# Will this change to a Trainium2 kernel pass its check?

The kernel runs 3 model parts in a row (bitnet, griffin, tinyllama) on the 8 cores of one Trainium2 chip. It is written with Tile and Bass and kept as a source tree under src/, which a build step joins into one file. The check builds it, runs it in the instruction-level simulator with the race detector on, and compares the outputs with a reference. The source before the change passes.

## The change

~~~diff
--- a/src/bitnet/down.py
+++ b/src/bitnet/down.py
@@ -1,29 +1,34 @@
-from src.bitnet.blocks import halves, hid_landing, mine, parts, size, tail_landing
+from src.bitnet.blocks import hid_landing, mine, parts, size, tail_landing
 from src.bitnet.config import FF_BLOCKS, TOKENS
 from src.common.dims import ALU, CORES, P
 from src.common.matmul import Turns, accumulate
-def group(k, g, ready=lambda: None):
+def pieces(k, g, ready=lambda: None):
     nc, ar, n = k.nc, k.ar, size(g)
     x2, y = parts(ar.sb("b_x2"), g), parts(ar.sb("b_y"), g)
     hid, tail = hid_landing(k, g), tail_landing(k, g)
-    h, ht = ar.sb("b_hidh")[:, :, :, halves(g)], ar.sb("b_hidth")[:, :, halves(g)]
     inner = [slice(i * n, (i + 1) * n) for i in range(FF_BLOCKS)]
-    for i, at in enumerate(inner):
-        nc.vector.tensor_copy(h[:, i], hid[:, :, at][:, :, mine(k, n)])
-    nc.vector.tensor_copy(ht, tail[:, :, mine(k, n)])
-    for j in range(3):
-        if j == 2:
-            pairs = [(ar.sb("b_wdx")[:, r, i, :], h[:, i, r, :]) for i in range(FF_BLOCKS) for r in range(CORES)]
-            pairs += [(ar.sb("b_wdtx")[:, r, :], ht[:, r, :]) for r in range(CORES)]
-        else:
-            cols = slice(j * P, j * P + P)
-            pairs = [(ar.sb("b_wd")[:, r, i, cols], hid[:, r, at]) for i, at in enumerate(inner) for r in range(CORES)]
-            pairs += [(ar.sb("b_wdt")[:, r, cols], tail[:, r, :]) for r in range(CORES)]
-        ps = ar.bank("b_down", j, (P, n if j < 2 else n // 2), k.f32)
+    def halved():
+        h, ht = ar.sb(f"b_hidh{g}"), ar.sb(f"b_hidth{g}")
+        for i, at in enumerate(inner):
+            nc.vector.tensor_copy(h[:, i], hid[:, :, at][:, :, mine(k, n)])
+        nc.vector.tensor_copy(ht[:], tail[:, :, mine(k, n)])
+        out = [(ar.sb("b_wdx")[:, r, i, :], h[:, i, r, :]) for i in range(FF_BLOCKS) for r in range(CORES)]
+        return out + [(ar.sb("b_wdtx")[:, r, :], ht[:, r, :]) for r in range(CORES)]
+    def full(j):
+        cols = slice(j * P, j * P + P)
+        out = [(ar.sb("b_wd")[:, r, i, cols], hid[:, r, at]) for i, at in enumerate(inner) for r in range(CORES)]
+        return out + [(ar.sb("b_wdt")[:, r, cols], tail[:, r, :]) for r in range(CORES)]
+    def block(j):
+        pairs = halved() if j == 2 else full(j)
+        ps = ar.bank("b_down2" if g == 2 else "b_down", j, (P, n if j < 2 else n // 2), k.f32)
         accumulate(nc, ps[:], pairs)
         nc.vector.tensor_tensor(y[j], ps[:], x2[j], ALU.add)
         if j == 1:
             ready()
+    return [lambda j=j: block(j) for j in range(3)]
+def group(k, g, ready=lambda: None):
+    for piece in pieces(k, g, ready):
+        piece()
 def rows(k):
     ar = k.ar
     turns = Turns(k.nc, ar, "b_rows")
--- a/src/bitnet/plan.py
+++ b/src/bitnet/plan.py
@@ -1,7 +1,7 @@
 from src.bitnet.config import CHUNKS, D, FF_BLOCKS, FF_OWN, FF_TAIL, HALF_T, KV_OWN, OWN, PIECES, RUN, T, TOKENS
 from src.common.arena import Item
 from src.common.dims import BF, CORES, F32, P
-from src.common.stages import B_ATTN, B_DOWN, B_IN, B_KV, B_OUT, B_Q, B_UP, G_OUT, LOAD, T_OUT
+from src.common.stages import B_ATTN, B_DOWN, B_IN, B_KV, B_OUT, B_Q, B_UP, G_GATE, G_OUT, LOAD, T_OUT
 ITEMS = [
     *(Item(f"b_x{b}_{i}", (m, s.stop - s.start), BF, LOAD, B_IN) for b, (_, m) in enumerate(TOKENS) for i, s in enumerate(PIECES)),
     Item("b_junk", (P, 3, D), BF, B_IN, B_IN),
@@ -26,14 +26,14 @@
     Item("b_wqx", (P, CHUNKS, P), BF, LOAD, B_ATTN),
     Item("b_wo", (P, CHUNKS, 256), BF, LOAD, B_OUT),
     Item("b_wox", (P, CHUNKS, P), BF, LOAD, B_OUT),
-    Item("b_wgu0", (P, 8, 2 * FF_OWN), BF, LOAD, B_UP),
-    Item("b_wgu1", (P, 8, 2 * FF_OWN), BF, LOAD, B_UP),
-    Item("b_wgu2", (P, 4, 2 * FF_OWN), BF, LOAD, B_UP),
-    Item("b_wgut", (P, CHUNKS, P), BF, B_ATTN, B_UP),
-    Item("b_wd", (P, CORES, FF_BLOCKS, 256), BF, B_Q, B_DOWN),
-    Item("b_wdx", (P, CORES, FF_BLOCKS, P), BF, B_OUT, B_DOWN),
-    Item("b_wdt", (FF_TAIL, CORES, 256), BF, B_Q, B_DOWN),
-    Item("b_wdtx", (FF_TAIL, CORES, P), BF, B_OUT, B_DOWN),
+    Item("b_wgu0", (P, 8, 2 * FF_OWN), BF, LOAD, G_GATE),
+    Item("b_wgu1", (P, 8, 2 * FF_OWN), BF, LOAD, G_GATE),
+    Item("b_wgu2", (P, 4, 2 * FF_OWN), BF, LOAD, G_GATE),
+    Item("b_wgut", (P, CHUNKS, P), BF, B_ATTN, G_GATE),
+    Item("b_wd", (P, CORES, FF_BLOCKS, 256), BF, B_Q, G_OUT),
+    Item("b_wdx", (P, CORES, FF_BLOCKS, P), BF, B_OUT, G_OUT),
+    Item("b_wdt", (FF_TAIL, CORES, 256), BF, B_Q, G_OUT),
+    Item("b_wdtx", (FF_TAIL, CORES, P), BF, B_OUT, G_OUT),
     Item("b_krot", (P, 3, 2, P), BF, B_Q, B_Q),
     Item("b_ktmp", (P, 3, 4, 2, 64), BF, B_Q, B_Q),
     Item("b_kT", (P, 2, T), BF, B_Q, B_ATTN),
@@ -46,16 +46,16 @@
     Item("b_soft", (P, 4), F32, B_ATTN, B_ATTN, 6),
     Item("b_mix", (P, OWN), BF, B_ATTN, B_OUT),
     Item("b_mixh", (P, CHUNKS, HALF_T), BF, B_OUT, B_OUT),
-    Item("b_hidh", (P, FF_BLOCKS, CORES, HALF_T), BF, B_UP, B_DOWN),
-    Item("b_hidth", (FF_TAIL, CORES, HALF_T), BF, B_UP, B_DOWN),
-    Item("b_x2", (P, OWN), F32, B_OUT, B_DOWN),
+    *(Item(f"b_hidh{g}", (P, FF_BLOCKS, CORES, n // 2), BF, B_DOWN, G_OUT if g == 2 else B_DOWN) for g, (_, n) in enumerate(TOKENS)),
+    *(Item(f"b_hidth{g}", (FF_TAIL, CORES, n // 2), BF, B_DOWN, G_OUT if g == 2 else B_DOWN) for g, (_, n) in enumerate(TOKENS)),
+    Item("b_x2", (P, OWN), F32, B_OUT, G_OUT),
     Item("b_x2g", (P, OWN), BF, B_OUT, B_UP),
     Item("b_sq", (P, OWN), BF, B_OUT, B_UP),
     Item("b_part", (1, T), F32, B_OUT, B_UP),
-    *(Item(f"b_rstd2_{g}", (P, n), F32, B_UP, B_UP) for g, (_, n) in enumerate(TOKENS)),
-    Item("b_act", (P, 3, P), F32, B_UP, B_UP, 3),
-    *(Item(f"b_hid{g}", (P, FF_BLOCKS * n), BF, B_UP, B_DOWN) for g, (_, n) in enumerate(TOKENS)),
-    *(Item(f"b_hidt{g}", (FF_TAIL, n), BF, B_UP, B_DOWN) for g, (_, n) in enumerate(TOKENS)),
+    *(Item(f"b_rstd2_{g}", (P, n), F32, B_UP, G_GATE if g == 2 else B_UP) for g, (_, n) in enumerate(TOKENS)),
+    Item("b_act", (P, 3, P), F32, B_UP, G_GATE, 3),
+    *(Item(f"b_hid{g}", (P, FF_BLOCKS * n), BF, B_UP, G_OUT if g == 2 else B_DOWN) for g, (_, n) in enumerate(TOKENS)),
+    *(Item(f"b_hidt{g}", (FF_TAIL, n), BF, B_UP, G_OUT if g == 2 else B_DOWN) for g, (_, n) in enumerate(TOKENS)),
     Item("b_y", (P, OWN), BF, B_UP, G_OUT),
     Item("b_yrow", (P, 3, 256), BF, B_DOWN, T_OUT),
     Item("b_yrowx", (64, 3, P), BF, B_DOWN, T_OUT),
@@ -63,6 +63,7 @@
 BANKS = {
     "b_x": (0, 1, 2, 3), "b_stat": (4,), "b_tables": (5, 6), "b_kv": (7, 0, 1), "b_q": (2, 3, 7),
     "b_s": (0, 1), "b_turn": (2, 3), "b_mix": (4,),
-    "b_out": (6, 7, 5), "b_up": (0, 1, 2, 3, 6, 7), "b_tail": (5,), "b_down": (6, 7, 4), "b_rows": (4, 5),
+    "b_out": (6, 7, 5), "b_up": (0, 1, 2, 3, 6, 7), "b_tail": (5,), "b_down": (6, 7, 4),
+    "b_up2": (0, 1, 6, 7, 2, 3), "b_down2": (0, 7, 4), "b_rows": (4, 5),
 }
 
--- a/src/bitnet/up.py
+++ b/src/bitnet/up.py
@@ -20,28 +20,33 @@
     for i in range(2):
         src = k.ar.sb(f"b_wgu{part}")[:, :, i * FF_OWN + FF_BLOCKS * P : (i + 1) * FF_OWN]
         k.nc.vector.tensor_copy(k.ar.sb("b_wgut")[:, chunks, 64 * i : 64 * i + FF_TAIL], src)
-def group(k, g, between=lambda: None):
-    nc, ar, n, held = k.nc, k.ar, size(g), None
+def pieces(k, g, between=lambda: None, early=False):
+    nc, ar, n, held = k.nc, k.ar, size(g), {}
     acts = moving(x2_landing(k, g), g)
-    for j in range(FF_BLOCKS):
-        ps = [ar.bank("b_up", 2 * (FF_BLOCKS * g + j) + i, (P, n), k.f32) for i in range(2)]
+    def block(j):
+        ps = held[j] = [ar.bank("b_up2" if early else "b_up", 2 * j + i, (P, n), k.f32) for i in range(2)]
         for i in range(2):
             accumulate(nc, ps[i][:], [(weight(k, c, i * FF_OWN + j * P), a) for c, a in acts])
             if (j, i) == (0, 0):
                 between()
-        if j == 0:
+        if j == 0 and not early:
             rstd_sum(k, g)
-            held = ps
-            continue
-        if j == 1:
+            return
+        if j == 1 and not early:
             rstd_spread(k, g)
-            leave(k, g, 0, held)
+            leave(k, g, 0, held[0])
         leave(k, g, j, ps)
-    k.marks[f"hid_{g}"] = k.ex.gather(hid_landing(k, g), ar.sb(f"b_hid{g}")[:])
-    ps, tail = ar.bank("b_tail", 0, (P, n), k.f32), ar.sb(f"b_hidt{g}")
-    accumulate(nc, ps[:], [(ar.sb("b_wgut")[:, c, :], a) for c, a in acts])
-    square_relu(k, g, tail, tail[:], ps, ps, FF_TAIL, 64)
-    k.ex.gather(tail_landing(k, g), tail[:])
+        if j == FF_BLOCKS - 1:
+            k.marks[f"hid_{g}"] = k.ex.gather(hid_landing(k, g), ar.sb(f"b_hid{g}")[:])
+    def tail():
+        ps, out = ar.bank("b_tail", 0, (P, n), k.f32), ar.sb(f"b_hidt{g}")
+        accumulate(nc, ps[:], [(ar.sb("b_wgut")[:, c, :], a) for c, a in acts])
+        square_relu(k, g, out, out[:], ps, ps, FF_TAIL, 64)
+        k.ex.gather(tail_landing(k, g), out[:])
+    return [lambda j=j: block(j) for j in range(FF_BLOCKS)] + [tail]
+def group(k, g, between=lambda: None):
+    for piece in pieces(k, g, between):
+        piece()
 def leave(k, g, j, ps):
     hid = k.ar.sb(f"b_hid{g}")
     square_relu(k, g, hid, hid[:, j * size(g) : (j + 1) * size(g)], ps[0], ps[1], P)
--- a/src/griffin/down.py
+++ b/src/griffin/down.py
@@ -3,7 +3,7 @@
 from src.griffin.config import FF_BLOCKS, OWN_H, T, TH, slot, tokens
 from src.griffin.up import hidden
 def landing(k, h):
-    return k.ex.view("ex_a", OWN_H, 4096 + h * CORES * OWN_H)
+    return k.ex.view("ex_a", OWN_H, h * CORES * OWN_H)
 def project(k, h):
     nc, ar = k.nc, k.ar
     hid, mine = ar.sb(f"g_hid{h}"), ar.sb(f"g_part{h}")
--- a/src/griffin/gates.py
+++ b/src/griffin/gates.py
@@ -1,6 +1,8 @@
-from src.common.dims import ACT, ALU
-from src.griffin.config import OWN, TH, slot, tokens
-from src.griffin.proj import landed, sums
+from src.common.dims import ACT, ALU, CORES
+from src.griffin.config import OWN_H, TH, slot, tokens
+from src.griffin.proj import landed, sums, u_landing
+def landing(k, h):
+    return k.ex.view("ex_a", OWN_H, h * CORES * OWN_H)
 def run(k, h):
     ar, got = k.ar, {}
     tiles = [ar.next("g_gate") for _ in range(2)]
@@ -9,7 +11,7 @@
         if i % 2:
             gates(k, h, i // 2, tiles[i // 2], got[i - 1], ps)
     blocks = [(ar.sb(w), j) for j in range(2) for w in ("g_wr", "g_wi")]
-    sums(k, f"g_gates{h}", blocks, landed(k.ex.view("ex_b", OWN, 4096), h), leave)
+    sums(k, f"g_gates{h}", blocks, landed(u_landing(k, h)), leave)
     for j in range(2):
         k.nc.scalar.activation(tiles[j][:, 3, :], tiles[j][:, 3, :], ACT.Sqrt, bias=1.0)
         scan(k, h, j, tiles[j])
@@ -34,5 +36,5 @@
     mine = ar.sb("g_mix")[:, slot(h)]
     nc.vector.tensor_tensor(mine[:, j * TH : (j + 1) * TH], trail[:, tokens(h)], ar.sb("g_side")[:, j, tokens(h)], ALU.mult)
     if j == 1:
-        k.marks[f"g_{h}"] = k.ex.gather(k.ex.view("ex_a", OWN)[:, :, slot(h)], mine)
+        k.marks[f"g_{h}"] = k.ex.gather(landing(k, h), mine)
 
--- a/src/griffin/out.py
+++ b/src/griffin/out.py
@@ -1,7 +1,8 @@
 from src.bitnet.blocks import parts
 from src.common import norms
 from src.common.dims import ACT, ALU
-from src.griffin.config import D, EPS, OWN, TH, slot, tokens
+from src.griffin import enter, gates
+from src.griffin.config import D, EPS, TH, slot, tokens
 from src.griffin.proj import landed, sums
 def run(k, h):
     nc, ar = k.nc, k.ar
@@ -13,10 +14,10 @@
         nc.vector.scalar_tensor_tensor(x2, ps[:], k.cols.col("g_b_o", j), y[j], ALU.add, ALU.add)
         nc.vector.tensor_scalar(mine[:, at], x2, k.cols.col("g_g_m", j), None, ALU.mult)
         if j == 1:
-            k.marks[f"x2b_{h}"] = k.ex.gather(k.ex.view("ex_b", OWN)[:, :, slot(h)], mine)
+            k.marks[f"x2b_{h}"] = k.ex.gather(enter.landing(k, h), mine)
         nc.scalar.activation(sq[j], x2, ACT.Square)
     blocks = [(ar.sb("g_wo"), j) for j in range(2)]
-    sums(k, f"g_out{h}", blocks, landed(k.ex.view("ex_a", OWN), h), leave)
+    sums(k, f"g_out{h}", blocks, landed(gates.landing(k, h)), leave)
     part = ar.sb("g_part")[:, tokens(h)]
     norms.partial_sums(nc, ar, part, sq, "g_stat")
     k.ex.stack(ar.sb("ex_p0")[:, tokens(h)], part)
--- a/src/griffin/plan.py
+++ b/src/griffin/plan.py
@@ -8,22 +8,22 @@
     Item("g_wr", (P, CHUNKS, 256), BF, B_UP, G_GATE),
     Item("g_wi", (P, CHUNKS, 256), BF, B_UP, G_GATE),
     Item("g_wo", (P, CHUNKS, 256), BF, B_UP, G_OUT),
-    Item("g_wg", (P, CHUNKS, FF_OWN), BF, B_DOWN, G_UP),
+    Item("g_wg", (P, CHUNKS, FF_OWN), BF, G_OUT, G_UP),
     Item("g_wm", (P, CHUNKS, FF_OWN), BF, B_DOWN, G_UP),
-    Item("g_wd", (P, FF_BLOCKS, D), BF, B_DOWN, G_DOWN),
+    Item("g_wd", (P, FF_BLOCKS, D), BF, G_OUT, G_DOWN),
     Item("g_col", (P, 32), F32, B_UP, G_DOWN),
     Item("g_xg", (P, OWN), BF, B_UP, G_PROJ),
     Item("g_sq", (P, OWN), BF, B_UP, G_OUT),
     Item("g_part", (1, 2 * T), F32, B_UP, G_UP),
-    Item("g_rstd", (P, T), F32, B_DOWN, G_PROJ),
+    Item("g_rstd", (P, T), F32, G_PROJ, G_PROJ),
     Item("g_rstd0", (P, TH), F32, G_UP, G_UP),
     Item("g_rstd1", (P, TH), F32, G_UP, G_UP),
     Item("g_diag", (P, TAPS, 2, P), BF, B_UP, G_PROJ),
     Item("g_pad", (P, 2, T + TAPS - 1), BF, B_UP, G_PROJ),
-    Item("g_tmp", (P, TH), F32, B_DOWN, G_UP, 8),
-    Item("g_side", (P, 2, T), F32, B_DOWN, G_GATE),
-    Item("g_u", (P, 2, T), F32, B_DOWN, G_GATE),
-    Item("g_ub", (P, OWN), BF, B_DOWN, G_GATE),
+    Item("g_tmp", (P, TH), F32, G_PROJ, G_UP, 8),
+    Item("g_side", (P, 2, T), F32, G_PROJ, G_GATE),
+    Item("g_u", (P, 2, T), F32, G_PROJ, G_GATE),
+    Item("g_ub", (P, OWN), BF, G_PROJ, G_GATE),
     Item("g_gate", (P, 6, TH), F32, G_GATE, G_GATE, 4),
     Item("g_trail", (P, 2, T), F32, G_GATE, G_GATE),
     Item("g_mix", (P, OWN), BF, G_GATE, G_OUT),
--- a/src/griffin/proj.py
+++ b/src/griffin/proj.py
@@ -1,9 +1,11 @@
-from src.common.dims import ACT, ALU, P
+from src.common.dims import ACT, ALU, CORES, P
 from src.common.matmul import Sum
-from src.griffin.config import CHUNKS, OWN, TAPS, TH, slot, tokens
+from src.griffin.config import CHUNKS, OWN_H, TAPS, TH, slot, tokens
 from src.griffin.enter import landing, rstd_spread, rstd_sum
-def landed(every, h):
-    return [every[:, c // 2, slot(h)][:, (c % 2) * TH : (c % 2 + 1) * TH] for c in range(CHUNKS)]
+def landed(every):
+    return [every[:, c // 2, (c % 2) * TH : (c % 2 + 1) * TH] for c in range(CHUNKS)]
+def u_landing(k, h):
+    return k.ex.view("ex_b", OWN_H, (2 + h) * CORES * OWN_H)
 def block(w, j, acts):
     return [(w[:, c, j * P : j * P + P], a) for c, a in enumerate(acts)]
 def sums(k, banks, blocks, acts, leave, first=0):
@@ -12,10 +14,9 @@
         Sum(k.nc, ps[:], len(acts)).add(block(w, j, acts))
         leave(i, ps)
 def run(k, h):
-    ar, every, ps = k.ar, landing(k, h), []
-    acts = [every[:, c // 2, (c % 2) * TH : (c % 2 + 1) * TH] for c in range(CHUNKS)]
+    ar, ps = k.ar, []
     steps = [lambda: None, lambda: rstd_sum(k, h), lambda: rstd_spread(k, h), lambda: None]
-    sums(k, f"g_proj{h}", [(ar.sb(w), j) for w in ("g_wu", "g_wy") for j in range(2)], acts, lambda i, p: (ps.append(p), steps[i]()))
+    sums(k, f"g_proj{h}", [(ar.sb(w), j) for w in ("g_wu", "g_wy") for j in range(2)], landed(landing(k, h)), lambda i, p: (ps.append(p), steps[i]()))
     for j in range(2):
         u(k, h, j, ps[j])
     for j in range(2):
@@ -42,7 +43,7 @@
         pad = ar.sb("g_pad")[:, j, :]
         Sum(nc, ps[:, j, :], TAPS).add([(ar.sb("g_diag")[:, i, j, :], pad[:, h * TH + i : h * TH + i + TH]) for i in range(TAPS)])
     nc.scalar.copy(mine, ps[:].rearrange("p j t -> p (j t)"))
-    k.marks[f"u_{h}"] = k.ex.gather(k.ex.view("ex_b", OWN, 4096)[:, :, slot(h)], mine)
+    k.marks[f"u_{h}"] = k.ex.gather(u_landing(k, h), mine)
     nc.vector.tensor_copy(ar.sb("g_u")[:, :, at], ps[:])
 def zero_pad(k):
     k.nc.gpsimd.memset(k.ar.sb("g_pad")[:, :, : TAPS - 1], 0.0)
--- a/src/griffin/up.py
+++ b/src/griffin/up.py
@@ -1,12 +1,13 @@
 from src.common.dims import ACT, ALU
-from src.griffin.config import FF_BLOCKS, OWN, TH
+from src.griffin import enter
+from src.griffin.config import FF_BLOCKS, TH
 from src.griffin.out import rstd_spread, rstd_sum
 from src.griffin.proj import landed, sums
 def hidden(j):
     return slice(j * TH, (j + 1) * TH)
 def run(k, h):
     ar, held = k.ar, []
-    acts = landed(k.ex.view("ex_b", OWN), h)
+    acts = landed(enter.landing(k, h))
     for j in range(FF_BLOCKS):
         sums(k, f"g_up{h}", [(ar.sb(w), j) for w in ("g_wg", "g_wm")], acts, lambda i, ps: held.append(ps), 2 * j)
         if j == 0:
--- a/src/schedule.py
+++ b/src/schedule.py
@@ -1,6 +1,7 @@
 from src.bitnet import attend, down, load, norm_in, out, qkv, up
 from src.common import consts
 from src.common.dims import ACT
+from src.common.weave import Weave
 from src.griffin import down as g_down
 from src.griffin import enter, gates, proj, rates
 from src.griffin import load as g_load
@@ -76,22 +77,31 @@
     tables_of_all(k)
     k.stream.run("g_wu", "g_wy", "g_wr", "g_wi", "g_wo")
     up.group(k, 1)
-    up.group(k, 2)
-    k.stream.run("g_wm", "g_wg")
+    out.rstd_sum(k, 2)
+    weave = Weave()
+    weave.add(up.pieces(k, 2, early=True))
+    k.stream.run("g_wm")
     for h in range(2):
         down.group(k, h, lambda: enter.ready(k, h))
+        if h == 0:
+            out.rstd_spread(k, 2)
+            weave.fill(1)
         enter.squares(k, h)
     k.nc.scalar.preload_act_table(ACT.Gelu_apprx_tanh)
-def griffin(k):
+    return weave
+def griffin(k, weave):
     proj.run(k, 0)
-    down.group(k, 2)
+    weave.fill(2)
     proj.run(k, 1)
     k.nc.scalar.preload_act_table(ACT.Exp)
-    for h in range(2):
-        gates.run(k, h)
-    k.stream.run("g_wd", after="g_1")
+    gates.run(k, 0)
+    weave.fill(1)
+    gates.run(k, 1)
+    k.stream.run("g_wg", "g_wd", after="g_1")
+    weave.add(down.pieces(k, 2))
     for h in range(2):
         g_out.run(k, h)
+        weave.fill(2)
     k.stream.run("t_k", "t_wk1", "t_wv", "t_wq", "t_v", after="x2b_1")
     down.rows(k)
     for h in range(2):
@@ -120,7 +130,6 @@
     t_out.finish(k)
 def run(k):
     with k.tc.manual_schedule():
-        bitnet(k)
-        griffin(k)
+        griffin(k, bitnet(k))
         tinyllama(k)
 
~~~

## Review

The diff splits the up stage of BitNet group 2 into pieces, of which the first runs in bitnet() and the others in griffin(), splits the down stage of group 2, already in griffin(), and moves it later, and adds bank lists b_up2 and b_down2. Starting from the schedule hunk: in what order do the stages, the marks and the stream calls run around the changed lines of src/schedule.py?

~~~text
$ cat -n src/schedule.py | sed -n '1,80p'
1	from src.bitnet import attend, down, load, norm_in, out, qkv, up
2	from src.common import consts
3	from src.common.dims import ACT
4	from src.griffin import down as g_down
5	from src.griffin import enter, gates, proj, rates
6	from src.griffin import load as g_load
7	from src.griffin import out as g_out
8	from src.griffin import up as g_up
9	from src.tinyllama import attend as t_attend
10	from src.tinyllama import cache, tables
11	from src.tinyllama import enter as t_enter
12	from src.tinyllama import load as t_load
13	from src.tinyllama import out as t_out
14	from src.tinyllama import qkv as t_qkv
15	def start(k):
16	    nc, stream = k.nc, k.stream
17	    load.gains_in(k)
18	    nc.scalar.preload_act_table(ACT.Exp)
19	    k.read_index(nc.vector)
20	    consts.make(nc, k.ar)
21	    load.clear(k)
22	    stream.run(*(f"b_x{b}_{i}" for i in range(2) for b in range(3)), "b_wkv", "b_rope")
23	    k.read_index(nc.sync, nc.gpsimd)
24	    consts.warm(nc, k.ar, "warm7", 9)
25	    norm_in.gains(k)
26	    consts.warm(nc, k.ar, "warm7", 5)
27	    stream.fine = True
28	    stream.run("b_wqx", "b_wq", "b_wo", "b_wox", "b_xown", "b_xownb", "b_xext")
29	    load.gains(k)
30	    stream.run("b_wgu0", "b_wgu1", "b_wgu2")
31	    later_columns(k)
32	    attend.masks(k)
33	def later_columns(k):
34	    g_load.columns(k)
35	    t_load.columns(k)
36	    k.cols.load("rows", "rows")
37	def tables_of_all(k):
38	    rates.columns(k)
39	    proj.zero_pad(k)
40	    proj.tap_matrices(k)
41	    tables.rotation(k)
42	    tables.masks(k)
43	    tables.zero_queries(k)
44	def first_projections(k):
45	    for g in range(3):
46	        qkv.kv(k, g)
47	    k.read_index(k.nc.scalar)
48	    norm_in.turn_rope(k)
49	    norm_in.rope_tables(k)
50	    heads = [qkv.queries(k, j) for j in (2, 0, 1)]
51	    for i, (sums, products, _) in enumerate(heads):
52	        sums()
53	        products()
54	        if i:
55	            heads[i - 1][2]()
56	        qkv.pick(k, i)
57	    for g in range(2):
58	        qkv.turn_keys(k, g)
59	    heads[2][2]()
60	def bitnet(k):
61	    start(k)
62	    norm_in.stats(k)
63	    norm_in.turn_x(k)
64	    norm_in.rstd(k)
65	    first_projections(k)
66	    attend.run(k, {1: lambda: None, 2: lambda: qkv.turn_keys(k, 2)})
67	    norm_in.residual(k)
68	    k.cols.turn("rows1", "b_s")
69	    k.nc.gpsimd.memset(k.ar.sb("b_wgut")[:], 0.0)
70	    out.run(k)
71	    k.stream.run("b_wd", "b_wdt", "b_wdx", "b_wdtx", after="x2_1")
72	    for part in range(3):
73	        up.pack_tails(k, part)
74	    up.group(k, 0, lambda: out.squares(k, 2))
75	    k.cols.turn("rows", "b_s")
76	    tables_of_all(k)
77	    k.stream.run("g_wu", "g_wy", "g_wr", "g_wi", "g_wo")
78	    up.group(k, 1)
79	    up.group(k, 2)
80	    k.stream.run("g_wm", "g_wg")
~~~

The diff changes the BANKS table and lifetimes of src/bitnet/plan.py. Which items and banks does the plan list in full, so that overlaps with the later stages can be worked out?

~~~text
$ cat -n src/bitnet/plan.py | sed -n '1,70p'
1	from src.bitnet.config import CHUNKS, D, FF_BLOCKS, FF_OWN, FF_TAIL, HALF_T, KV_OWN, OWN, PIECES, RUN, T, TOKENS
2	from src.common.arena import Item
3	from src.common.dims import BF, CORES, F32, P
4	from src.common.stages import B_ATTN, B_DOWN, B_IN, B_KV, B_OUT, B_Q, B_UP, G_OUT, LOAD, T_OUT
5	ITEMS = [
6	    *(Item(f"b_x{b}_{i}", (m, s.stop - s.start), BF, LOAD, B_IN) for b, (_, m) in enumerate(TOKENS) for i, s in enumerate(PIECES)),
7	    Item("b_junk", (P, 3, D), BF, B_IN, B_IN),
8	    Item("b_wkv", (P, 2, CHUNKS, KV_OWN), BF, LOAD, B_KV),
9	    Item("b_ga", (CHUNKS // RUN, RUN * P), BF, LOAD, B_IN),
10	    Item("b_ga32", (P, CHUNKS), F32, LOAD, B_IN),
11	    Item("b_kvrow", (P, 3, 2, KV_OWN), BF, B_KV, B_Q),
12	    Item("b_kvall", (P, 3, 2, 640), BF, B_Q, B_Q),
13	    Item("b_kv", (P, 3, 2, 2, P), BF, B_Q, B_ATTN),
14	    Item("b_xown", (P, 2, 256), BF, LOAD, B_ATTN),
15	    Item("b_xownb", (64, 256), BF, LOAD, B_ATTN),
16	    Item("b_xext", (64, 3, P), BF, LOAD, B_ATTN),
17	    Item("b_xT", (P, CHUNKS, T), BF, B_IN, B_ATTN),
18	    Item("b_xres", (P, OWN), F32, B_IN, B_OUT),
19	    Item("b_stat", (P, 16), F32, LOAD, B_DOWN),
20	    Item("b_rope", (P, 2, 3, 64), BF, LOAD, B_Q),
21	    Item("b_rstd", (P, T), F32, B_IN, B_Q),
22	    Item("b_cosq", (P, T), F32, B_IN, B_ATTN),
23	    Item("b_sinq", (P, T), F32, B_IN, B_ATTN),
24	    Item("b_turn", (P, T), BF, B_Q, B_ATTN, 6),
25	    Item("b_wq", (P, CHUNKS, 256), BF, LOAD, B_Q),
26	    Item("b_wqx", (P, CHUNKS, P), BF, LOAD, B_ATTN),
27	    Item("b_wo", (P, CHUNKS, 256), BF, LOAD, B_OUT),
28	    Item("b_wox", (P, CHUNKS, P), BF, LOAD, B_OUT),
29	    Item("b_wgu0", (P, 8, 2 * FF_OWN), BF, LOAD, B_UP),
30	    Item("b_wgu1", (P, 8, 2 * FF_OWN), BF, LOAD, B_UP),
31	    Item("b_wgu2", (P, 4, 2 * FF_OWN), BF, LOAD, B_UP),
32	    Item("b_wgut", (P, CHUNKS, P), BF, B_ATTN, B_UP),
33	    Item("b_wd", (P, CORES, FF_BLOCKS, 256), BF, B_Q, B_DOWN),
34	    Item("b_wdx", (P, CORES, FF_BLOCKS, P), BF, B_OUT, B_DOWN),
35	    Item("b_wdt", (FF_TAIL, CORES, 256), BF, B_Q, B_DOWN),
36	    Item("b_wdtx", (FF_TAIL, CORES, P), BF, B_OUT, B_DOWN),
37	    Item("b_krot", (P, 3, 2, P), BF, B_Q, B_Q),
38	    Item("b_ktmp", (P, 3, 4, 2, 64), BF, B_Q, B_Q),
39	    Item("b_kT", (P, 2, T), BF, B_Q, B_ATTN),
40	    Item("b_qT", (P, 2, T), BF, B_Q, B_ATTN),
41	    Item("b_qx", (P, HALF_T), BF, B_Q, B_ATTN),
42	    Item("b_masks", (64, 2, 192), BF, LOAD, B_IN),
43	    Item("b_maskx", (64, 192), BF, LOAD, B_ATTN),
44	    Item("b_p", (P, T), BF, B_ATTN, B_ATTN, 6),
45	    Item("b_pT", (P, 3, P), BF, B_ATTN, B_ATTN, 3),
46	    Item("b_soft", (P, 4), F32, B_ATTN, B_ATTN, 6),
47	    Item("b_mix", (P, OWN), BF, B_ATTN, B_OUT),
48	    Item("b_mixh", (P, CHUNKS, HALF_T), BF, B_OUT, B_OUT),
49	    Item("b_hidh", (P, FF_BLOCKS, CORES, HALF_T), BF, B_UP, B_DOWN),
50	    Item("b_hidth", (FF_TAIL, CORES, HALF_T), BF, B_UP, B_DOWN),
51	    Item("b_x2", (P, OWN), F32, B_OUT, B_DOWN),
52	    Item("b_x2g", (P, OWN), BF, B_OUT, B_UP),
53	    Item("b_sq", (P, OWN), BF, B_OUT, B_UP),
54	    Item("b_part", (1, T), F32, B_OUT, B_UP),
55	    *(Item(f"b_rstd2_{g}", (P, n), F32, B_UP, B_UP) for g, (_, n) in enumerate(TOKENS)),
56	    Item("b_act", (P, 3, P), F32, B_UP, B_UP, 3),
57	    *(Item(f"b_hid{g}", (P, FF_BLOCKS * n), BF, B_UP, B_DOWN) for g, (_, n) in enumerate(TOKENS)),
58	    *(Item(f"b_hidt{g}", (FF_TAIL, n), BF, B_UP, B_DOWN) for g, (_, n) in enumerate(TOKENS)),
59	    Item("b_y", (P, OWN), BF, B_UP, G_OUT),
60	    Item("b_yrow", (P, 3, 256), BF, B_DOWN, T_OUT),
61	    Item("b_yrowx", (64, 3, P), BF, B_DOWN, T_OUT),
62	]
63	BANKS = {
64	    "b_x": (0, 1, 2, 3), "b_stat": (4,), "b_tables": (5, 6), "b_kv": (7, 0, 1), "b_q": (2, 3, 7),
65	    "b_s": (0, 1), "b_turn": (2, 3), "b_mix": (4,),
66	    "b_out": (6, 7, 5), "b_up": (0, 1, 2, 3, 6, 7), "b_tail": (5,), "b_down": (6, 7, 4), "b_rows": (4, 5),
67	}
~~~

The diff moves many Griffin items in src/griffin/plan.py. Which items and banks does that file declare, and which banks do the g_proj, g_gates and g_out lists share with banks 0, 1, 2, 3, 5, 6, 7 and 4 of the diff?

~~~text
$ cat -n src/griffin/plan.py | sed -n '1,60p'
1	from src.common.arena import Item
2	from src.common.dims import BF, CORES, F32, P
3	from src.common.stages import B_DOWN, B_UP, G_DOWN, G_GATE, G_OUT, G_PROJ, G_UP, T_OUT
4	from src.griffin.config import CHUNKS, D, FF_BLOCKS, FF_OWN, OWN, OWN_H, T, TAPS, TH
5	ITEMS = [
6	    Item("g_wu", (P, CHUNKS, 256), BF, B_UP, G_PROJ),
7	    Item("g_wy", (P, CHUNKS, 256), BF, B_UP, G_PROJ),
8	    Item("g_wr", (P, CHUNKS, 256), BF, B_UP, G_GATE),
9	    Item("g_wi", (P, CHUNKS, 256), BF, B_UP, G_GATE),
10	    Item("g_wo", (P, CHUNKS, 256), BF, B_UP, G_OUT),
11	    Item("g_wg", (P, CHUNKS, FF_OWN), BF, B_DOWN, G_UP),
12	    Item("g_wm", (P, CHUNKS, FF_OWN), BF, B_DOWN, G_UP),
13	    Item("g_wd", (P, FF_BLOCKS, D), BF, B_DOWN, G_DOWN),
14	    Item("g_col", (P, 32), F32, B_UP, G_DOWN),
15	    Item("g_xg", (P, OWN), BF, B_UP, G_PROJ),
16	    Item("g_sq", (P, OWN), BF, B_UP, G_OUT),
17	    Item("g_part", (1, 2 * T), F32, B_UP, G_UP),
18	    Item("g_rstd", (P, T), F32, B_DOWN, G_PROJ),
19	    Item("g_rstd0", (P, TH), F32, G_UP, G_UP),
20	    Item("g_rstd1", (P, TH), F32, G_UP, G_UP),
21	    Item("g_diag", (P, TAPS, 2, P), BF, B_UP, G_PROJ),
22	    Item("g_pad", (P, 2, T + TAPS - 1), BF, B_UP, G_PROJ),
23	    Item("g_tmp", (P, TH), F32, B_DOWN, G_UP, 8),
24	    Item("g_side", (P, 2, T), F32, B_DOWN, G_GATE),
25	    Item("g_u", (P, 2, T), F32, B_DOWN, G_GATE),
26	    Item("g_ub", (P, OWN), BF, B_DOWN, G_GATE),
27	    Item("g_gate", (P, 6, TH), F32, G_GATE, G_GATE, 4),
28	    Item("g_trail", (P, 2, T), F32, G_GATE, G_GATE),
29	    Item("g_mix", (P, OWN), BF, G_GATE, G_OUT),
30	    Item("g_x2", (P, OWN), F32, G_OUT, G_DOWN),
31	    Item("g_x2g", (P, OWN), BF, G_OUT, G_UP),
32	    Item("g_part0", (P, CORES, OWN_H), BF, G_UP, G_DOWN),
33	    Item("g_part1", (P, CORES, OWN_H), BF, G_UP, G_DOWN),
34	    Item("g_hid0", (P, FF_BLOCKS * TH), BF, G_UP, G_DOWN),
35	    Item("g_hid1", (P, FF_BLOCKS * TH), BF, G_UP, G_DOWN),
36	    Item("g_y", (P, OWN), BF, G_DOWN, T_OUT),
37	    Item("g_yrow", (P, 2, 256), BF, G_DOWN, T_OUT),
38	]
39	BANKS = {
40	    "g_stat": (5,), "g_conv": (5, 1), "g_proj0": (0, 1, 2, 3), "g_proj1": (4, 6, 7, 0),
41	    "g_gates0": (0, 1, 6, 7), "g_gates1": (2, 3, 4, 0), "g_out0": (1, 6), "g_out1": (2, 3),
42	    "g_up0": (0, 1, 2, 3), "g_up1": (4, 6, 7, 0), "g_down0": (1, 2), "g_down1": (3, 5), "g_sum": (0, 4, 6, 7), "g_rows": (4,),
43	}
~~~

The diff imports Weave from src.common.weave and uses ex.gather, ex.view and ar.bank. Where are Weave, Item, bank, view, gather and the marks defined and used across src?

~~~text
$ grep -rnE 'class |def (bank|sb|view|gather|stack|next|add|fill|landing|hid_landing|tail_landing|x2_landing|run)\b|marks|\.view\(' src
src/griffin/gates.py:4:def run(k, h):
src/griffin/gates.py:12:    sums(k, f"g_gates{h}", blocks, landed(k.ex.view("ex_b", OWN, 4096), h), leave)
src/griffin/gates.py:37:        k.marks[f"g_{h}"] = k.ex.gather(k.ex.view("ex_a", OWN)[:, :, slot(h)], mine)
src/griffin/down.py:5:def landing(k, h):
src/griffin/down.py:6:    return k.ex.view("ex_a", OWN_H, 4096 + h * CORES * OWN_H)
src/griffin/down.py:16:    k.marks[f"y1_{h}"] = k.ex.scatter(landing(k, h), mine[:])
src/griffin/proj.py:14:def run(k, h):
src/griffin/proj.py:45:    k.marks[f"u_{h}"] = k.ex.gather(k.ex.view("ex_b", OWN, 4096)[:, :, slot(h)], mine)
src/griffin/enter.py:5:def landing(k, h):
src/griffin/enter.py:6:    return k.ex.view("ex_b", OWN_H, h * CORES * OWN_H)
src/griffin/enter.py:12:    k.marks[f"y0_{h}"] = k.ex.gather(landing(k, h), mine)
src/griffin/up.py:7:def run(k, h):
src/griffin/up.py:9:    acts = landed(k.ex.view("ex_b", OWN), h)
src/griffin/out.py:6:def run(k, h):
src/griffin/out.py:16:            k.marks[f"x2b_{h}"] = k.ex.gather(k.ex.view("ex_b", OWN)[:, :, slot(h)], mine)
src/griffin/out.py:19:    sums(k, f"g_out{h}", blocks, landed(k.ex.view("ex_a", OWN), h), leave)
src/schedule.py:121:def run(k):
src/common/rank0.py:11:class RowSink:
src/common/rank0.py:33:                wait_for(k.tc, copy, k.marks[after], "the exchange goes first")
src/common/kit.py:7:class Core:
src/common/kit.py:14:class Kit:
src/common/kit.py:22:        self.marks = {}
src/common/arena.py:8:class Item:
src/common/arena.py:33:class Arena:
src/common/arena.py:45:    def sb(self, name):
src/common/arena.py:49:    def next(self, name):
src/common/arena.py:54:    def bank(self, name, i, shape, dtype):
src/common/stream.py:15:class Stream:
src/common/stream.py:20:    def run(self, *items, after=None, queue="big"):
src/common/stream.py:31:            wait_for(tc, section, self.k.marks[after], "the exchange goes first")
src/common/weave.py:1:class Weave:
src/common/weave.py:4:    def add(self, pieces):
src/common/weave.py:6:    def fill(self, n=1):
src/common/consts.py:34:class Columns:
src/common/consts.py:42:    def add(self, name, rows):
src/common/matmul.py:2:class Sum:
src/common/matmul.py:5:    def add(self, pairs):
src/common/matmul.py:13:class Turns:
src/common/matmul.py:16:    def bank(self, shape):
src/common/exchange.py:7:class Exchange:
(72 lines in all)
~~~

The grep pointed to Arena at src/common/arena.py:33 and bank at line 54; the Griffin plan printed g_proj0 as banks 0 to 3, and the diff gives b_up2 as 0, 1, 6, 7, 2, 3. How does the arena place tiles and how does a bank change hands when an old tile is still being read?

~~~text
$ cat -n src/common/arena.py | sed -n '1,66p'
1	from dataclasses import dataclass
2	from src.common.dims import row_bytes
3	SBUF_BYTES = 206 * 1024
4	BANK_BYTES = 2048
5	BANKS = 8
6	ALIGN = 64
7	@dataclass(frozen=True)
8	class Item:
9	    name: str
10	    shape: tuple
11	    dtype: object
12	    first: int
13	    last: int
14	    copies: int = 1
15	    def one(self):
16	        return -(-row_bytes(self.shape, self.dtype) // ALIGN) * ALIGN
17	    def bytes(self):
18	        return self.one() * self.copies
19	def pack(items):
20	    placed, offsets = [], {}
21	    for it in sorted(items, key=lambda i: (-i.bytes(), i.first, i.name)):
22	        live = sorted((o, o + n) for o, n, a, b in placed if a <= it.last and it.first <= b)
23	        at = 0
24	        for lo, hi in live:
25	            if lo - at >= it.bytes():
26	                break
27	            at = max(at, hi)
28	        assert at + it.bytes() <= SBUF_BYTES, f"arena: no room for {it.name} at {at}, {it.bytes()} bytes"
29	        assert it.name not in offsets, f"arena: {it.name} is listed twice"
30	        offsets[it.name] = at
31	        placed.append((at, it.bytes(), it.first, it.last))
32	    return offsets
33	class Arena:
34	    def __init__(self, tc, stack, items, banks):
35	        self.items = {it.name: it for it in items}
36	        self.offsets = pack(items)
37	        self.pool = stack.enter_context(tc.sbuf_pool(name="arena", bufs=1))
38	        self.banks = stack.enter_context(tc.psum_pool(name="banks", bufs=1))
39	        self.plan = banks
40	        self.tiles, self.turn, self.made = {}, {}, 0
41	    def _tile(self, it, copy):
42	        self.made += 1
43	        tag = f"{it.name}_{self.made}"
44	        return self.pool.tile(list(it.shape), it.dtype, name=tag, tag=tag, offset=self.offsets[it.name] + copy * it.one())
45	    def sb(self, name):
46	        if name not in self.tiles:
47	            self.tiles[name] = self._tile(self.items[name], 0)
48	        return self.tiles[name]
49	    def next(self, name):
50	        it = self.items[name]
51	        n = self.turn.get(name, 0)
52	        self.turn[name] = n + 1
53	        return self._tile(it, n % it.copies)
54	    def bank(self, name, i, shape, dtype):
55	        k = self.plan[name][i % len(self.plan[name])]
56	        assert k * BANK_BYTES + row_bytes(shape, dtype) <= BANKS * BANK_BYTES, shape
57	        self.made += 1
58	        tag = f"bank{k}_{self.made}"
59	        return self.banks.tile(list(shape), dtype, name=tag, tag=tag, offset=k * BANK_BYTES)
~~~

The grep pointed to the class Exchange at src/common/exchange.py:7, and the diff moves landings in ex_a and ex_b. What do gather, view and scatter wait for before another core's bytes are written, and who clears or counts the semaphores?

~~~text
$ cat -n src/common/exchange.py | sed -n '1,80p'
1	from src.common.arena import Item
2	from src.common.dims import BF, CORES, F32, GROUPS, P
3	from src.common.stages import LAST, LOAD
4	SENDS = 40
5	BUFFERS = {"ex_a": (P, 9216, BF), "ex_b": (P, 9216, BF), "ex_t": (48, 2560, BF), "ex_p0": (CORES, 320, F32), "ex_p1": (CORES, 512, F32)}
6	ITEMS = [Item(n, (p, c), t, LOAD, LAST) for n, (p, c, t) in BUFFERS.items()]
7	class Exchange:
8	    def __init__(self, tc, stack, arena):
9	        self.tc, self.scope, self.ar = tc, stack, arena
10	        self.bufs = [arena.sb(n)[:] for n in BUFFERS]
11	    def claim(self, buf):
12	        self.bufs.append(buf)
13	    def open(self):
14	        self.cc = self.scope.enter_context(self.tc.collective(replica_groups=GROUPS, shared_outs=self.bufs, sems=SENDS))
15	        self.free = list(self.cc.sems)
16	    def view(self, name, width, at=0, rows=None):
17	        buf = self.ar.sb(name)
18	        n = buf.shape[0] if rows is None else rows
19	        return buf[:n, at : at + CORES * width].rearrange("p (r f) -> p r f", r=CORES)
20	    def _send(self, every, mine, **pattern):
21	        sem = self.free.pop(0)
22	        inc = self.cc.remote_dma_broadcast_einops(every, mine, remote_sem=sem, **pattern)
23	        sent = self.cc.last_trigger
24	        self.cc.wait_inc(sem, inc, acquire=[every])
25	        return sent
26	    def gather(self, every, mine):
27	        return self._send(every, mine, repeat="R p f -> S p R f")
28	    def scatter(self, every, mine):
29	        return self._send(every, mine, rearrange="R p S f -> S p R f")
30	    def stack(self, every, mine):
31	        return self._send(every, mine, repeat="R p f -> S (R p) f")
~~~

The plan uses TOKENS, OWN and OWN_H without their values and the diff calls hid_landing, tail_landing and x2_landing. Where in the BitNet folder are the landings, views and sizes set, and which offsets in ex_a and ex_b do they take?

~~~text
$ grep -rnE 'landing|\.view\(|TOKENS =|OWN =|FF_BLOCKS|FF_OWN|FF_TAIL|HALF_T|def |return|ex_[abp]|rstd2|bank\(' src/bitnet/blocks.py
2:from src.bitnet.config import FF_BLOCKS, FF_TAIL, KV_OWN, TOKENS
4:def size(g):
5:    return TOKENS[g][1]
6:def span(g):
8:    return slice(a, a + n)
9:def halves(g):
11:    return slice(a // 2, (a + n) // 2)
12:def part(g):
14:    return slice(5 * a // 2, 5 * (a + n) // 2)
15:def inner(n):
16:    return slice(0, n), slice(n, 2 * n), slice(2 * n, 5 * n // 2)
17:def whole(k, name, g):
18:    return k.ar.sb(name)[:, part(g)]
19:def parts(own, g):
20:    return [own[:, part(g)][:, s] for s in inner(size(g))]
21:def kv_landing(k, g):
22:    name, at = (("ex_a", 7680), ("ex_b", 6400), ("ex_b", 7680))[g]
23:    return k.ex.view(name, 2 * KV_OWN, at, rows=size(g))
24:def mix_landing(k, g):
25:    return k.ex.view("ex_a", 5 * size(g) // 2, 3 * CORES * TOKENS[g][0])
26:def x2_landing(k, g):
27:    return k.ex.view("ex_b", 5 * size(g) // 2, CORES * part(g).start) if g < 2 else k.ex.view("ex_a", 5 * size(g) // 2, 7680)
28:def hid_landing(k, g):
29:    return k.ex.view("ex_a", FF_BLOCKS * size(g), FF_BLOCKS * CORES * TOKENS[g][0])
30:def tail_landing(k, g):
31:    return k.ex.view("ex_t", size(g), CORES * TOKENS[g][0], rows=FF_TAIL)
32:def moving(every, g):
35:    return full + [(16 + q, every[:, q::4, s[2]]) for q in range(4)]
36:def mine(k, n, engine=None):
37:    return bass.ds(k.core(engine or k.nc.vector).half * (n // 2), n // 2)
38:def half_moving(k, every, g, t):
45:    return [(c, t[:, c, :]) for cs in (range(0, 16, 2), range(1, 16, 2), range(16, 20)) for c in cs]
~~~

src/bitnet/blocks.py puts x2 of group 2 at ex_a 7680 and the hid landings by FF_BLOCKS times CORES. Hazards named: (a) a PSUM tile held from rstd_sum to rstd_spread across down.group 0, which now stand apart in the schedule, (b) landings overwritten early, (c) shared SBUF bytes, (d) weave counts. For (a): which bank do rstd_sum and rstd_spread of src/bitnet/out.py use?

~~~text
$ cat -n src/bitnet/out.py | sed -n '1,75p'
1	from src.bitnet.blocks import halves, half_moving, mine, mix_landing, moving, parts, size, span, whole, x2_landing
2	from src.bitnet.config import D, EPS
3	from src.common import norms
4	from src.common.dims import ACT, ALU, P
5	from src.common.matmul import accumulate
6	def group(k, g, between=lambda: None):
7	    nc, ar, n = k.nc, k.ar, size(g)
8	    x2, x2g, sq, res = (parts(ar.sb(name), g) for name in ("b_x2", "b_x2g", "b_sq", "b_xres"))
9	    every = mix_landing(k, g)
10	    acts, own = moving(every, g), half_moving(k, every, g, ar.sb("b_mixh")[:, :, halves(g)])
11	    for j in range(3):
12	        w = ar.sb("b_wo")[:, :, j * P : j * P + P] if j < 2 else ar.sb("b_wox")
13	        ps = ar.bank("b_out", j, (P, n if j < 2 else n // 2), k.f32)
14	        accumulate(nc, ps[:], [(w[:, c, :], a) for c, a in (acts if j < 2 else own)])
15	        nc.vector.tensor_tensor(x2[j], ps[:], res[j], ALU.add)
16	        nc.vector.tensor_scalar(x2g[j], x2[j], k.cols.col("b_gm", j), None, ALU.mult)
17	        if j == 2:
18	            k.marks[f"x2_{g}"] = k.ex.gather(x2_landing(k, g), whole(k, "b_x2g", g))
19	        nc.scalar.activation(sq[j], x2[j], ACT.Square)
20	        if j == 0:
21	            between()
22	def squares(k, g):
23	    nc, ar, n = k.nc, k.ar, size(g)
24	    sq = parts(ar.sb("b_sq"), g)
25	    ps = ar.bank("b_stat", 0, (1, 3 * n // 2), k.f32)
26	    one, out = ar.sb("ones")[:, :1], ar.sb("b_part")[:, span(g)]
27	    accumulate(nc, ps[:, :n], [(one, sq[j]) for j in range(2)])
28	    accumulate(nc, ps[:, n:], [(one, sq[2])])
29	    nc.vector.tensor_copy(out, ps[:, :n])
30	    half = out[:, mine(k, n)]
31	    nc.vector.tensor_tensor(half, half, ps[:, n:], ALU.add)
32	    k.ex.stack(ar.sb("ex_p0")[:, span(g)], out)
33	def run(k):
34	    group(k, 0)
35	    group(k, 1, lambda: squares(k, 0))
36	    group(k, 2, lambda: squares(k, 1))
37	def rstd_sum(k, g):
38	    ar, at = k.ar, 6 + g
39	    norms.rstd_sum(k.nc, ar, [ar.sb("ex_p0")[:, span(g)]], ar.sb("b_stat")[:, at : at + 1], size(g), D, EPS, "b_stat")
40	def rstd_spread(k, g):
41	    ar, at = k.ar, 6 + g
42	    norms.rstd_spread(k.nc, ar, ar.sb(f"b_rstd2_{g}"), ar.sb("b_stat")[:, at : at + 1], size(g), "b_stat")
~~~

Arena.bank hands out a fresh tile at a fixed bank offset, and pack keeps tiles apart by stage alone. For hazards (b), (c) and (d): what sizes do the config files give, which lines name the exchange buffers, and what do Weave.fill and g_tmp, g_rstd and g_u users look like?

~~~text
$ grep -rnE '^(T|TH|D|OWN|OWN_H|TOKENS|FF_BLOCKS|FF_OWN|FF_TAIL|KV_OWN|HALF_T|T, .*|D, .*|OWN, .*|FF.*) = |"ex_[abtp][01]?"|pieces|g_tmp"|"g_rstd"|"g_ub?"|"g_side"|"b_stat"' src
src/griffin/gates.py:12:    sums(k, f"g_gates{h}", blocks, landed(k.ex.view("ex_b", OWN, 4096), h), leave)
src/griffin/gates.py:26:    nc.vector.scalar_tensor_tensor(iu, ti, 1.0, ar.sb("g_u")[:, j, tokens(h)], ALU.add, ALU.mult)
src/griffin/gates.py:35:    nc.vector.tensor_tensor(mine[:, j * TH : (j + 1) * TH], trail[:, tokens(h)], ar.sb("g_side")[:, j, tokens(h)], ALU.mult)
src/griffin/gates.py:37:        k.marks[f"g_{h}"] = k.ex.gather(k.ex.view("ex_a", OWN)[:, :, slot(h)], mine)
src/griffin/down.py:6:    return k.ex.view("ex_a", OWN_H, 4096 + h * CORES * OWN_H)
src/griffin/down.py:34:    def pieces(rank, rows):
src/griffin/down.py:37:    k.sinks[1].send(pieces)
src/griffin/proj.py:25:    t = k.ar.next("g_tmp")
src/griffin/proj.py:26:    k.nc.vector.tensor_tensor(t[:], ps[:], k.ar.sb("g_rstd")[:, tokens(h)], ALU.mult)
src/griffin/proj.py:40:    mine = ar.sb("g_ub")[:, slot(h)]
src/griffin/proj.py:45:    k.marks[f"u_{h}"] = k.ex.gather(k.ex.view("ex_b", OWN, 4096)[:, :, slot(h)], mine)
src/griffin/proj.py:46:    nc.vector.tensor_copy(ar.sb("g_u")[:, :, at], ps[:])
src/griffin/proj.py:51:    out = k.ar.sb("g_side")[:, j, tokens(h)]
src/griffin/config.py:1:T, D = 256, 2048
src/griffin/config.py:4:OWN = 2 * T
src/griffin/config.py:5:OWN_H = 2 * TH
src/griffin/config.py:9:FF_OWN = 512
src/griffin/config.py:10:FF_BLOCKS = FF_OWN // 128
src/griffin/plan.py:18:    Item("g_rstd", (P, T), F32, B_DOWN, G_PROJ),
src/griffin/plan.py:23:    Item("g_tmp", (P, TH), F32, B_DOWN, G_UP, 8),
src/griffin/plan.py:24:    Item("g_side", (P, 2, T), F32, B_DOWN, G_GATE),
src/griffin/plan.py:25:    Item("g_u", (P, 2, T), F32, B_DOWN, G_GATE),
src/griffin/plan.py:26:    Item("g_ub", (P, OWN), BF, B_DOWN, G_GATE),
src/griffin/enter.py:6:    return k.ex.view("ex_b", OWN_H, h * CORES * OWN_H)
src/griffin/enter.py:18:    k.ex.stack(ar.sb("ex_p1")[:, tokens(h)], part)
src/griffin/enter.py:21:    norms.rstd_sum(k.nc, k.ar, [k.ar.sb("ex_p1")[:, tokens(h)]], k.ar.sb("g_col")[:, at : at + 1], TH, D, EPS, "g_stat")
src/griffin/enter.py:24:    norms.rstd_spread(k.nc, k.ar, k.ar.sb("g_rstd")[:, tokens(h)], k.ar.sb("g_col")[:, at : at + 1], TH, "g_stat")
src/griffin/up.py:9:    acts = landed(k.ex.view("ex_b", OWN), h)
src/griffin/up.py:20:    t, rstd, hid = [k.ar.next("g_tmp") for _ in range(2)], k.ar.sb(f"g_rstd{h}"), k.ar.sb(f"g_hid{h}")
src/griffin/out.py:16:            k.marks[f"x2b_{h}"] = k.ex.gather(k.ex.view("ex_b", OWN)[:, :, slot(h)], mine)
src/griffin/out.py:19:    sums(k, f"g_out{h}", blocks, landed(k.ex.view("ex_a", OWN), h), leave)
src/griffin/out.py:22:    k.ex.stack(ar.sb("ex_p0")[:, tokens(h)], part)
src/griffin/out.py:25:    norms.rstd_sum(k.nc, k.ar, [k.ar.sb("ex_p0")[:, tokens(h)]], k.ar.sb("g_col")[:, at : at + 1], TH, D, EPS, "g_stat")
src/common/rank0.py:16:    def send(self, pieces):
src/common/rank0.py:22:            todo = pieces(rank, self.rows)
src/common/stream.py:26:        pieces = self.loads[item](self.k, tile)
src/common/stream.py:28:            pieces = [piece for pair in pieces for piece in cut(*pair)]
src/common/stream.py:29:        section = self.issue(tile, pieces, queue)
src/common/stream.py:32:    def issue(self, tile, pieces, queue):
src/common/stream.py:37:        with tc.tile_critical(done={(sem, 16 * len(pieces)): [tile[:]]}) as section:
(97 lines in all)
~~~

The schedule's old line order lets the stream load t_k after x2b_1, before down.rows, and the diff stretches several items to G_OUT. For hazard (c): at which stages do the TinyLlama items begin, and which sizes do they add beside the stretched items?

~~~text
$ cat -n src/tinyllama/plan.py | sed -n '1,75p'
1	from src.common.arena import Item
2	from src.common.dims import BF, CORES, F32, P
3	from src.common.stages import G_DOWN, G_UP, B_UP, T_ATTN, T_OUT, T_QKV
4	from src.tinyllama.config import B, CHUNKS, D, E, G, KEYS, NB, PAIRS, QUADS, ROWS, S, SC
5	ITEMS = [
6	    Item("t_k", (P, NB, SC * E), BF, G_UP, G_DOWN),
7	    Item("t_kT", (P, PAIRS, S), BF, G_DOWN, T_ATTN),
8	    Item("t_v", (P, NB, SC * E), BF, G_UP, T_ATTN),
9	    Item("t_wq", (P, CHUNKS, G * E), BF, G_UP, T_QKV),
10	    Item("t_wk", (P, CHUNKS, 2 * E), BF, G_UP, T_QKV),
11	    Item("t_wk1", (P, CHUNKS, E), BF, G_UP, T_QKV),
12	    Item("t_wv", (P, CHUNKS, E), BF, G_UP, T_QKV),
13	    Item("t_rot", (P, 2, E), BF, B_UP, T_QKV),
14	    Item("t_rot32", (P, 3, 2, E), F32, B_UP, B_UP),
15	    Item("t_maskn", (P, 2, NB), BF, B_UP, T_ATTN),
16	    Item("t_mask4", (P, 4), F32, B_UP, T_ATTN),
17	    Item("t_mask16", (P, 16), F32, B_UP, B_UP),
18	    Item("t_xg", (P, 2, B), BF, G_DOWN, T_QKV),
19	    Item("t_sq", (P, 2 * B), BF, G_DOWN, T_QKV),
20	    Item("t_part", (1, B), F32, G_DOWN, T_QKV),
21	    Item("t_mine", (CORES, NB), F32, T_QKV, T_QKV),
22	    Item("t_x", (P, CHUNKS, NB), BF, T_QKV, T_QKV),
23	    Item("t_stat", (P, 8), F32, T_QKV, T_ATTN),
24	    Item("t_rstd", (P, NB), F32, T_QKV, T_QKV),
25	    Item("t_qb", (P, 4, NB), BF, T_QKV, T_QKV),
26	    Item("t_kb", (P, NB), BF, T_QKV, T_QKV),
27	    Item("t_qs", (P, QUADS, 2, 32), BF, B_UP, T_ATTN),
28	    Item("t_knew", (P, NB), BF, T_QKV, T_ATTN),
29	    Item("t_vnew", (NB, E), BF, T_QKV, T_ATTN),
30	    Item("t_p", (P, 2, KEYS), BF, T_ATTN, T_ATTN),
31	    Item("t_pT", (P, SC + 1, ROWS), BF, T_ATTN, T_ATTN),
32	    Item("t_pick", (P, 2, 4 * E), F32, T_ATTN, T_ATTN),
33	    Item("t_mix", (P, 2, E), BF, T_ATTN, T_ATTN),
34	    Item("t_soft0", (P, 4), F32, T_ATTN, T_ATTN),
35	    Item("t_soft1", (P, 4), F32, T_ATTN, T_ATTN),
36	    Item("t_wo", (P, CHUNKS, 256), BF, G_DOWN, T_OUT),
37	    Item("t_yT", (P, 2, B), BF, T_OUT, T_OUT),
38	    Item("t_y", (B, 2, D // 2), BF, T_OUT, T_OUT),
39	    Item("t_mixT", (P, 4, NB), BF, T_ATTN, T_OUT),
40	]
41	BANKS = {
42	    "t_cache": (4, 5), "t_stat": (4,), "t_qkv": (0, 1, 2, 3), "t_s": (0, 2), "t_turn": (4, 5), "t_mix": (6, 7),
43	    "t_out": (0, 1, 2, 3),
44	}
~~~

rstd_sum leaves its result in column 6+g of b_stat and rstd_spread reads that column, so no PSUM tile is passed between them in src/bitnet/out.py. Hazard (b) remains: the diff moves griffin down landings to ex_a 0 to 4096. Which TinyLlama lines place landings, send exchanges or read them, and at which offsets?

~~~text
$ grep -rnE 'view\(|ex\.|ex_|bank\(|^def |landing' src/tinyllama
src/tinyllama/tables.py:4:def rotation(k):
src/tinyllama/tables.py:16:def masks(k):
src/tinyllama/tables.py:25:def zero_queries(k):
src/tinyllama/enter.py:6:def ready(k, j):
src/tinyllama/enter.py:12:        k.marks["y1"] = k.ex.gather(k.ex.view("ex_b", 2 * B), ar.sb("t_xg")[:].rearrange("p j b -> p (j b)"))
src/tinyllama/enter.py:15:        k.ex.stack(ar.sb("ex_p1")[:, :B], ar.sb("t_part")[:])
src/tinyllama/enter.py:16:def mine(k):
src/tinyllama/enter.py:19:    every = k.ex.view("ex_b", 2 * B).rearrange("p r (j b) -> p (r j) b", j=2)
src/tinyllama/enter.py:21:    nc.vector.tensor_copy(ar.sb("t_mine")[:], ar.sb("ex_p1")[:, at])
src/tinyllama/enter.py:22:def rstd_sum(k):
src/tinyllama/enter.py:24:def rstd_spread(k):
src/tinyllama/cache.py:4:def turn_keys(k, pairs=range(PAIRS)):
src/tinyllama/cache.py:8:        ps = turns.bank((P, S))
src/tinyllama/attend.py:6:def scores(k, rb, quads, rows):
src/tinyllama/attend.py:8:    s = ar.bank("t_s", rb, (P, KEYS), k.f32)
src/tinyllama/attend.py:17:def softmax(k, rb, s, rows):
src/tinyllama/attend.py:20:def stats(k, rb, rows):
src/tinyllama/attend.py:22:def turn(k, rb, rows):
src/tinyllama/attend.py:25:    ps = turns.bank((P, SC + 1, P))
src/tinyllama/attend.py:33:def mix(k, rb, quads, rows):
src/tinyllama/attend.py:35:    ps = ar.bank("t_mix", rb, (P, 4, E), k.f32)
src/tinyllama/attend.py:50:def run(k):
src/tinyllama/attend.py:59:    ps = ar.bank("t_turn", 0, (E, 192), BF)
src/tinyllama/load.py:3:def weight(name):
src/tinyllama/load.py:5:def cache(name):
src/tinyllama/load.py:15:def double_keys(k):
src/tinyllama/load.py:18:def columns(k):
src/tinyllama/qkv.py:5:def run(k):
src/tinyllama/qkv.py:8:    q, new, v = ar.bank("t_qkv", 0, (P, 4, NB), k.f32), ar.bank("t_qkv", 2, (P, NB), k.f32), ar.bank("t_qkv", 3, (NB, E), k.f32)
src/tinyllama/qkv.py:18:def queries(k, ps):
src/tinyllama/qkv.py:23:    turned = ar.bank("t_qkv", 1, (P, 2, 4, PAIRS), k.f32)
src/tinyllama/qkv.py:34:def keys(k, ps):
src/tinyllama/qkv.py:37:    turned = ar.bank("t_qkv", 2, (P, NB), k.f32)
src/tinyllama/out.py:6:def send_mix(k):
src/tinyllama/out.py:7:    k.ex.gather(k.ex.view("ex_b", 4 * NB, MIX_AT), k.ar.sb("t_mixT")[:].rearrange("p m b -> p (m b)"))
src/tinyllama/out.py:8:def project(k):
src/tinyllama/out.py:10:    mix = k.ex.view("ex_b", 4 * NB, MIX_AT)
src/tinyllama/out.py:14:        ps = ar.bank("t_out", j, (P, B), k.f32)
src/tinyllama/out.py:18:    k.ex.gather(k.ex.view("ex_b", 2 * B, OUT_AT), y[:].rearrange("p j b -> p (j b)"))
src/tinyllama/out.py:19:def finish(k):
(42 lines in all)
~~~

The TinyLlama lines printed name views in ex_b, and none in ex_a, so the moved down landing meets no later writer there. For hazard (d): does Weave.fill pop in order and accept a short list, and what are the BitNet TOKENS and FF_BLOCKS and the PSUM lines of norms and griffin?

~~~text
$ grep -rnE '\bpop\(|piece\(|range\(n\)|range\(min|self\.(todo|pieces|left|waiting|queue) |^TOKENS|^FF_|^T, |^HALF_T|^SLOTS|^TH |bank\(.*(stat|conv|name|banks)|g_conv' src
src/griffin/proj.py:11:        ps = k.ar.bank(banks, first + i, (P, TH), k.f32)
src/griffin/proj.py:39:    ps = ar.bank("g_conv", h, (P, 2, TH), k.f32)
src/griffin/config.py:1:T, D = 256, 2048
src/griffin/config.py:9:FF_OWN = 512
src/griffin/config.py:10:FF_BLOCKS = FF_OWN // 128
src/griffin/plan.py:40:    "g_stat": (5,), "g_conv": (5, 1), "g_proj0": (0, 1, 2, 3), "g_proj1": (4, 6, 7, 0),
src/common/rank0.py:17:        self.sem = self.k.ex.free.pop(0)
src/common/arena.py:54:    def bank(self, name, i, shape, dtype):
src/common/stream.py:12:        return [(out[:, i : i + 1, at], in_[:, i : i + 1, at]) for i in range(n) for at in spans]
src/common/stream.py:18:        self.sems = {q: [k.tc.alloc_semaphore(f"{q}{i}", fresh=True) for i in range(n)] for q, n in RING.items()}
src/common/weave.py:3:        self.todo = []
src/common/weave.py:5:        self.todo += pieces
src/common/weave.py:8:            piece()
src/common/weave.py:9:        self.todo = self.todo[n:]
src/common/consts.py:21:    for _ in range(n):
src/common/consts.py:53:        self.first, self.pieces = self.n, []
src/common/matmul.py:18:        return self.ar.bank(self.banks, self.n, shape, BF)
src/common/exchange.py:21:        sem = self.free.pop(0)
src/build.py:27:        n = todo.pop()
src/bitnet/config.py:1:T, D = 320, 2560
src/bitnet/config.py:6:TOKENS = ((0, 128), (128, 128), (256, 64))
src/bitnet/config.py:7:HALF_T = T // 2
src/bitnet/config.py:13:FF_OWN = FF // 8
src/bitnet/config.py:14:FF_BLOCKS = FF_OWN // 128
src/bitnet/config.py:15:FF_TAIL = FF_OWN - 128 * FF_BLOCKS
src/bitnet/norm_in.py:10:    ps = ar.bank("b_stat", 0, (P, RUN, 8), BF)
src/bitnet/norm_in.py:51:    rows = ar.bank("b_stat", 0, (P, T), k.f32)
src/bitnet/out.py:25:    ps = ar.bank("b_stat", 0, (1, 3 * n // 2), k.f32)
~~~

The last grep showed BitNet TOKENS with starts 0, 128, 256, and a Weave that runs pieces in list order and accepts a short list. It did not show the PSUM lines of norms or the value of FF. Hazard (a) looks closed on printed lines; the SBUF packing stays open. Does the check agree?

## Verdict

1. The change weaves up and down of BitNet group 2 into Griffin, extends SBUF lifetimes, adds b_up2 and b_down2, and moves the Griffin landings.
2. PSUM: each early piece allocates and drains its own banks. proj.run holds banks 0 to 3, or 4, 6, 7, 0, but weave.fill runs between its calls. rstd_sum passes column 6+g of b_stat to rstd_spread. No held tile is seen crossing a piece.
3. ex_a: OWN_H is 256 (TH 128), so the gates and down landings cover 0 to 4096. Group 2 hid starts at FF_BLOCKS*8*256, 6144 with FF_BLOCKS likely 3; its x2 starts at 7680. Neither is overwritten. Old hid 0 and 1 are read by down.group 0 and 1 before a core sends u_0, and g_0 needs u_0 of every core. y1_h needs x2b_h, sent after the g_h landing is read. The down landing at its old place, 4096 to 8192, would have hit group 2.
4. ex_b: y0 and x2b use 0 to 4096, u uses 4096 to 8192, below 9216. y0_h follows tail_h of every core, sent after x2_h is read; u_h is again ordered by y0_h.
5. Weave: likely three blocks and a tail meet fills 1, 2, 1; three down pieces meet 2, 2.
6. Stages: g_wg and g_wd start at G_OUT, after the woven up pieces end. Open: fragmentation in pack, and whether b_y, read by down.rows after t_k is issued, lies on a G_UP tile. That weighs most, but likely holds.

Forecast: passes.

## The check

~~~text
tile_stack_bitnet_griffin_tinyllama.py: 45 modules, 1723 lines
Relative error of output 0 in the simulator: 5.371e-03
Relative error of output 1 in the simulator: 6.940e-03
Relative error of output 2 in the simulator: 7.062e-03
1 passed
~~~

## What the pass rests on

The changed kernel passed, so the SBUF packing left open did not break the run. The early pieces of group 2 no longer call rstd_sum and rstd_spread themselves; the schedule does, rstd_sum before down.group 0 and rstd_spread just before weave.fill(1). Does the kernel fail when the first piece runs before rstd_spread has written b_rstd2_2?

With early=True, block in src/bitnet/up.py skips rstd_sum and rstd_spread, so the order in src/schedule.py alone puts the write of b_rstd2_2 before the first woven piece. The patch swaps the two lines after down.group 0: the piece then multiplies its sums by b_rstd2_2 before anything has been written to that tile. The kernel should stop on a read of unwritten SBUF.

~~~diff
--- a/src/schedule.py
+++ b/src/schedule.py
@@ -84,8 +84,8 @@
     for h in range(2):
         down.group(k, h, lambda: enter.ready(k, h))
         if h == 0:
+            weave.fill(1)
             out.rstd_spread(k, 2)
-            weave.fill(1)
         enter.squares(k, h)
     k.nc.scalar.preload_act_table(ACT.Gelu_apprx_tanh)
     return weave
~~~

Bad read: the build succeeds, and the simulator stops on a read of b_rstd2_2 whose bytes are uninitialized or last written through another tensor, in the vector work of block 0 of group 2.

~~~text
tile_stack_bitnet_griffin_tinyllama.py: 45 modules, 1723 lines
E   concourse.bass_interp.WorkerFailure: Worker process crashed during simulation: 2 (exit code 1), 5 (exit code 1), 6 (exit code 1), 8 (exit code 1)
E   Worker 2 raised RuntimeError: Attempt to read data for sbuf tensor b_rstd2_2_232_1977 (id: 147) accessed memory that's uninitialized [len(self.mem_ids) = 232]
E   caused by RuntimeError: in instruction I-1980: OpDebugInfo(OpDebugInfoData { op_name: None, tensorizer_id: None, filename: Some("tile_stack_bitnet_griffin_tinyllama.py"), lineno: Some(1001), bass_funcname: Some("bitnet_up__square_relu.<locals>.body.<locals>.<lambda>"), kernel_name: Some("test_tile_stack_bitnet_griffin_tinyllama:timed_kernel"), 
E   (The other workers' errors are in this exception's `raised`, and on stderr.)
1 failed
~~~

## Why

In src/bitnet/up.py the early pieces skip rstd_sum and rstd_spread. src/schedule.py calls out.rstd_sum(k, 2) before down.group 0 and out.rstd_spread(k, 2), which writes b_rstd2_2, just before the first weave.fill(1). With rstd_spread and that fill swapped, the build succeeded and worker 2 stopped in square_relu on a read of uninitialized b_rstd2_2; in the order of the change the check passed. This bears out that one order. No run isolates the exchange landings, the bank lists, the weave counts or the SBUF packing, which was still open at the verdict. In these runs, the kernel held where rstd_spread of group 2 came before the first square_relu that reads b_rstd2_2, and failed where it came after.

Read before the verdict: src/schedule.py:1-80, src/bitnet/plan.py:1-70, src/griffin/plan.py:1-60, src/common/arena.py:1-66, src/common/exchange.py:1-80, src/bitnet/out.py:1-75, src/tinyllama/plan.py:1-75.
